# Will this change to a Trainium2 kernel pass its check?

The kernel runs 3 model parts in a row (unet, mamba780, pythia1b) on the 8 cores of one Trainium2 chip. It is written with Tile and Bass and kept as a source tree under src/, which a build step joins into one file. The check builds it, runs it in the instruction-level simulator with the race detector on, and compares the outputs with a reference. The source before the change passes.

## The change

~~~diff
--- a/src/common/kit.py
+++ b/src/common/kit.py
@@ -17,7 +17,7 @@
         self.pe, self.act, self.dve, self.pool = (tc.alloc_semaphore(f"{n}_at") for n in ("pe", "act", "dve", "pool"))
         self.par = [tc.alloc_semaphore(f"par{i}") for i in range(5)]
         self.ring = [tc.alloc_semaphore(f"ring{i}") for i in range(RING)]
-        self.sent, self.gone, self.settled = (tc.alloc_semaphore(n) for n in ("sent", "gone", "settled"))
+        self.sent, self.gone, self.rows, self.settled = (tc.alloc_semaphore(n) for n in ("sent", "gone", "rows", "settled"))
         self.recv = [tc.alloc_semaphore(f"recv{i}", fresh=True) for i in range(LANES)]
         self.credit = [tc.alloc_semaphore(f"credit{i}", fresh=True) for i in range(4)]
 def whole(tensor):
--- a/src/mamba/block.py
+++ b/src/mamba/block.py
@@ -14,10 +14,11 @@
     n = ssd.chunk(kit, n, 1, first)
     n = out.run(kit, n, 2, 7)
     n = ssd.values(kit, n, 1)
-    for b in (0, 1, 3):
-        n = handover.block(kit, n, b, (1, 2))
+    n = handover.block(kit, n, 0, (1, 2))
+    n = handover.block(kit, n, 1, (1, 2))
+    n = handover.block(kit, n, 3, (1, 2))
     g.wait_ge(s.act, n.act)
     exchange.grant(kit, 3, [m["Z0"], m["Z1"]])
     exchange.grant(kit, 0, [m["GP"]])
-    return n
+    return out.run(kit, n, 0, 0)
 
--- a/src/mamba/ssd.py
+++ b/src/mamba/ssd.py
@@ -4,7 +4,7 @@
 from src.mamba import proj
 from src.mamba.config import ORDER
 LANE = {2: 3, 0: 4, 1: 2}
-INSIDE, BEFORE, DECAY, TURNED = (0, 5, 0), (3, None, 2), (None, (1, 2), (1, 2)), (4, 4, 3)
+INSIDE, BEFORE, DECAY, TURNED = (0, 5, 0), (3, None, 2), (None, (1, 2), (1, 2)), (4, 4, 0)
 def wide(col):
     return col.unsqueeze(2).to_broadcast([128, 6, 64])
 def heads(ap):
--- a/src/pythia/attn.py
+++ b/src/pythia/attn.py
@@ -9,7 +9,7 @@
         pe.wait_ge(s.ring[load % 8], 16 * (load // 8 + 1))
     pe.wait_ge(s.par[4], 16 * PARAM_LOADS)
     for t in range(16):
-        pe.wait_ge(s.dve, ready - 15 + t)
+        pe.wait_ge(s.dve, ready)
         g = slice(32 * (t % 4), 32 * (t % 4) + 32)
         for ps, a, b in halves:
             pe.matmul(ps[g], m["hA"][:, t], m["pqkv"][:, t, a:b], start=t < 4, stop=t >= 12 and t % 4 != 0)
@@ -72,7 +72,7 @@
 def softmax(kit, n):
     nc, m, s = kit.nc, kit.m, kit.s
     v, sx, p = nc.vector, m["sx"], m["pr"][:, 0:129]
-    v.wait_ge(s.dve, n.dve - 1)
+    v.wait_ge(s.dve, n.dve)
     v.tensor_reduce(sx[:, 0:1], m["sall"][:, 0:129], AX.X, ALU.max, negate=True).then_inc(s.dve)
     v.wait_ge(s.dve, n.dve + 1)
     v.tensor_scalar_mul(sx[:, 1:2], sx[:, 0:1], 0.0625).then_inc(s.dve)
--- a/src/pythia/block.py
+++ b/src/pythia/block.py
@@ -1,30 +1,29 @@
 from src.mamba import out, ssd
 from src.pythia import attn, ffn, final, norm
 def project(kit, n):
-    ready, decayed = n.dve + 24, []
+    ready, decayed = n.dve + 12, []
     def decays(kit, n):
         decayed.append(ssd.decays(kit, n, 2))
         return decayed[0]
     n = norm.run(kit, n, decays)
     n = ssd.links(kit, n, 2, decayed[0].act)
     n = attn.project(kit, n, ready)
-    return ffn.up(kit, n, ready + 16), n
+    return ffn.up(kit, n, ready + 4), n
 def attend(kit, n, qkv, values):
     up = n
     n = ssd.quadratic(kit, n, 2, values, qkv.dve)
     inside = n.pe
     n = attn.combine(kit, n, qkv.act, qkv.dve)
     combined = n.dve
+    n = ffn.hidden(kit, n, up.act, up.dve)
+    hid = n.act - 1
     n = ssd.gated(kit, n, 2, inside)
     gated = n.dve
     n = attn.scores(kit, n, combined)
     scored = n.pe
+    n = attn.turn(kit, n, scored)
+    n = attn.softmax(kit, n)
     n = ssd.turned(kit, n, 2, gated)
-    n = attn.turn(kit, n, scored)
-    n = ffn.hidden(kit, n, up.act, up.dve)
-    hid = n.act - 1
-    n = attn.softmax(kit, n)
-    n = out.run(kit, n, 0, 0)
     ffn.down(kit, hid)
     n = attn.weighted(kit, n)
     n = attn.values(kit, n, n.dve)
--- a/src/pythia/ffn.py
+++ b/src/pythia/ffn.py
@@ -7,7 +7,7 @@
     for load in range(UP, UP + 4):
         pe.wait_ge(s.ring[load % 8], 16 * (load // 8 + 1))
     for t in range(16):
-        pe.wait_ge(s.dve, ready - 15 + t)
+        pe.wait_ge(s.dve, ready)
         g = slice(32 * (t % 4), 32 * (t % 4) + 32)
         for i in range(2):
             mm = pe.matmul(kit.ps[(3, 7)[i]][g], m["hM"][:, t], m["pup"][:, t, 512 * i : 512 * i + 512], start=t < 4, stop=t >= 12)
--- a/src/pythia/final.py
+++ b/src/pythia/final.py
@@ -1,4 +1,5 @@
 from src.common import exchange
+from src.common import pe as pe_warm
 from src.common.kit import ALU
 from src.pythia.config import FIRST
 def send(kit, n):
@@ -13,6 +14,7 @@
     ps = kit.ps[5][:, 0:384].rearrange("p (c t) -> p c t", c=16)
     for lo, hi in ((0, 12), (12, 16)):
         pe.matmul(ps[:, lo:hi], m["identb"], m["xs"][:, lo % 12 : lo % 12 + hi - lo, FIRST:], start=lo == 0, stop=False)
+    pe_warm.warm(kit, 4, 10)
     pe.wait_ge(s.recv[0], 128)
     for r in range(8):
         mm = pe.matmul(kit.ps[5][:, 0:384], m["identb"], m["GP"][:, r], start=False, stop=r == 7)
--- a/src/pythia/norm.py
+++ b/src/pythia/norm.py
@@ -47,7 +47,6 @@
             pe.wait_ge(s.pool, n.pool + 1)
         else:
             pe.wait_ge(s.dve, n.dve + 5)
-        pe_warm.warm(kit, 5, 6)
         mm = pe.matmul(rows[:, i], st[:, col : col + 1].to_broadcast([32, 128]), m["identf"][R, R], start=True, stop=True)
     mm.then_inc(s.pe)
     v.wait_ge(s.act, n.act + 1)
@@ -56,10 +55,13 @@
     v.wait_ge(s.dve, n.dve + 7)
     v.tensor_tensor(m["xh"], m["xh"], rows[:, 1:2].to_broadcast([128, 12, 32]), ALU.mult).then_inc(s.dve)
     v.wait_ge(s.dve, n.dve + 8)
-    for name, gain, shift in (("hA", GA, BA), ("hM", GM, BM)):
-        for t in range(16):
-            g, b = (m["pp"][:, i + t : i + t + 1] for i in (gain, shift))
-            v.tensor_scalar(m[name][:, t], m["xh"][:, t % 12], g, b, ALU.mult, ALU.add).then_inc(s.dve)
-    pe_warm.warm(kit, 5, 8)
-    return then._replace(pe=then.pe + 1, dve=n.dve + 40, pool=n.pool + 1)
+    for k, (name, gain, shift) in enumerate((("hA", GA, BA), ("hM", GM, BM))):
+        for lo, hi in ((0, 12), (12, 16)):
+            x, width = m["xh"][:, lo % 12 : lo % 12 + hi - lo], hi - lo
+            g, b = (m["pp"][:, i + lo : i + hi].unsqueeze(2).to_broadcast([128, width, 32]) for i in (gain, shift))
+            v.tensor_tensor(m["xgain"][:, lo:hi], x, g, ALU.mult).then_inc(s.dve)
+            v.wait_ge(s.dve, n.dve + 9 + 4 * k + lo // 6)
+            v.tensor_tensor(m[name][:, lo:hi], m["xgain"][:, lo:hi], b, ALU.add).then_inc(s.dve)
+    pe_warm.warm(kit, 5, 4)
+    return then._replace(pe=then.pe + 1, dve=n.dve + 16, pool=n.pool + 1)
 
--- a/src/pythia/plan.py
+++ b/src/pythia/plan.py
@@ -20,6 +20,7 @@
     ("xs", 192704, (128, 12, 32), BF16, P_LN, P_END),
     ("hA", 68800, (128, 16, 32), BF16, P_LN, P_QKV),
     ("hM", 69824, (128, 16, 32), BF16, P_LN, P_FF),
+    ("xgain", 40960, (128, 16, 32), F32, P_LN, P_LN),
     ("lst", 211968, (128, 32), F32, P_LN, P_LN),
     ("qkvp", 199616, (128, 3, 256), BF16, P_QKV, P_QKV),
     ("rt", 59392, (128, 4, 2, 32), F32, P_QKV, P_QKV),
--- a/src/schedule.py
+++ b/src/schedule.py
@@ -37,8 +37,10 @@
     return cache.turn(kit, n, range(6), (2, 6))
 def settle(kit, n):
     g, s = kit.nc.gpsimd, kit.s
-    for lane, count in ((6, 64), (5, 64), (7, 16), (0, 128)):
+    for lane, count in ((5, 64), (6, 64), (7, 16)):
         g.wait_ge(s.recv[lane], count)
+        g.sem_inc(s.rows, 1)
+    g.wait_ge(s.recv[0], 128)
     g.wait_ge(s.sent, n.sent)
     g.wait_ge(s.gone, 16 * GRANTS)
     for i in range(8):
@@ -60,7 +62,7 @@
             stream.hold(kit, s.pe, n.pe - proj.PE_END + group)
             at = pythia_weights.rest(kit, name, at)
         n = block.scan(kit, n)
-        values = n.pool - 4
+        values = n.pool - 5
         rows = n
         n, qkv = pythia_block.project(kit, n)
         stream.hold(kit, s.pe, qkv.pe)
@@ -71,9 +73,11 @@
         done[s.pool, rows.pool] = [m["y0n"]]
         done[s.act, n.act] = done[s.dve, n.dve] = [m["orow"]]
         done[s.pool, n.pool] = []
-        done[s.settled, 1] = [ap for name, ap in m.items() if name not in ("y0n", "orow")] + kit.ps
+        for i, b in enumerate((2, 0, 1)):
+            done[s.rows, i + 1] = [m[f"Z{b}"]]
+        done[s.settled, 1] = [ap for name, ap in m.items() if name not in ("y0n", "orow", "Z0", "Z1", "Z2")] + kit.ps
     handover.store(kit)
-    for b in range(3):
+    for b in (2, 0, 1):
         out.store(kit, b)
     kit.nc.sync.dma_start(out=kit.outs[2], in_=m["orow"])
 
--- a/src/unet/attn.py
+++ b/src/unet/attn.py
@@ -2,85 +2,86 @@
 from src.common import exchange
 from src.common.kit import ACT, ALU, AX, N
 from src.unet.config import BK, BQ, BV, WK, WQ, WV
-PE_AT, ACT_AT, DVE_AT = (8, 12, 17, 22, 26), (8, 11, 15, 19, 21), (6, 12, 18, 24, 28)
 PE_END, ACT_END, DVE_END = 31, 24, 32
-S_AT = (4, 7, 11, 15, 20)
-O_AT = (12, 17, 22, 26, 30)
-M_AT = (15 + 1, 20 + 1, 25, 29, 31)
-MOUT_AT = (15, 19, 21, 23, 24)
-P_AT = (3, 4, 7, 8, 10, 11, 13, 14, 17, 18)
-MAX_AT = (2, 3, 4, 5, 8, 9, 14, 15, 20, 21)
-def scores(kit, n, b):
-    nc, m, s = kit.nc, kit.m, kit.s
-    for h in range(2):
-        rows = slice(64 * h, 64 * h + 64)
-        mm = nc.tensor.matmul(kit.ps[(2 + h, 6 + h)[b % 2]], m["q"][rows, 128 * b : 128 * b + 128], m["km"][rows, b // 4], start=True, stop=True)
-    mm.then_inc(s.pe)
+S_AT, T_AT = (4, 6, 8, 10, 13), (11, 15, 19, 23, 27)
+O_AT, M_AT = (14, 18, 22, 26, 30), (17, 21, 25, 29, 31)
+P_AT = (3, 4, 6, 7, 9, 10, 11, 12, 14, 15)
+TOUT_ACT, MOUT_AT = (13, 16, 18, 20, 22), (17, 19, 21, 23, 24)
+MAX_AT = (2, 3, 4, 5, 6, 7, 9, 10, 12, 13)
+TOUT_DVE, OOUT_AT = (11, 17, 21, 25, 29), (16, 20, 24, 28, 32)
+def banks(b):
+    return (6, 7) if b % 2 else (2, 3)
 def project_pe(kit, n):
     nc, m, s = kit.nc, kit.m, kit.s
     pe = nc.tensor
     def weights(first):
         for load in range(first, first + 3):
             pe.wait_ge(s.ring[load % 8], 16 * (load // 8 + 1))
-    def tiles(bank, w, lo, rhs, width):
+    def tiles(bank, w, lo, rhs, width, first=False):
         for t in range(10):
-            if bank == 0:
+            if first:
                 pe.wait_ge(s.dve, n.dve - 9 + t)
             mm = pe.matmul(kit.ps[bank][:, 0:width], m[w][:, t, lo : lo + 128], rhs(t), start=t == 0, stop=t == 9)
         mm.then_inc(s.pe)
-    def values(b):
-        for t in range(10):
-            ps = kit.ps[6 + b // 2][:, 256 * (b % 2) : 256 * (b % 2) + 256]
-            mm = pe.matmul(ps, m["hp"][:, t, 2 + 128 * b : 130 + 128 * b], m["wv"][:, t], start=t == 0, stop=t == 9)
-        return mm
+    def values(i):
+        for b in (2 * i, 2 * i + 1):
+            for t in range(10):
+                ps = kit.ps[4 + i][:, 256 * (b % 2) : 256 * (b % 2) + 256]
+                mm = pe.matmul(ps, m["hp"][:, t, 2 + 128 * b : 130 + 128 * b], m["wv"][:, t], start=t == 0, stop=t == 9)
+        mm.then_inc(s.pe)
     h = lambda t: m["hp"][:, t, 2:514]
     weights(WK)
     pe.wait_ge(s.act, n.act)
-    tiles(0, "wk", 0, h, 512)
+    tiles(0, "wk", 0, h, 512, True)
     weights(WQ)
     tiles(1, "wq", 0, h, 512)
     weights(WV)
     weights(WV + 3)
     values(0)
-    values(1).then_inc(s.pe)
     pe.wait_ge(s.act, n.act + 1)
     pe.wait_ge(s.dve, n.dve + 1)
     scores(kit, n, 0)
-    values(2)
-    values(3).then_inc(s.pe)
+    values(1)
+    scores(kit, n, 1)
     weights(WK + 3)
-    tiles(4, "wk", 128, h, 512)
-    pe.wait_ge(s.act, n.act + 5)
-    scores(kit, n, 1)
+    tiles(0, "wk", 128, h, 512)
+    pe.wait_ge(s.act, n.act + P_AT[1])
+    scores(kit, n, 2)
     weights(WQ + 3)
     pe.wait_ge(s.pool, n.pool + 2)
-    tiles(5, "wq", 128, lambda t: m["hx"][:, t], 128)
+    tiles(1, "wq", 128, lambda t: m["hx"][:, t], 128)
+    pe.wait_ge(s.act, n.act + P_AT[3])
+    scores(kit, n, 3)
+def scores(kit, n, b):
+    nc, m, s = kit.nc, kit.m, kit.s
+    for h in range(2):
+        rows = slice(64 * h, 64 * h + 64)
+        mm = nc.tensor.matmul(kit.ps[banks(b)[h]], m["q"][rows, 128 * b : 128 * b + 128], m["km"][rows, b // 4], start=True, stop=True)
+    mm.then_inc(s.pe)
 def attend_pe(kit, n):
     nc, m, s = kit.nc, kit.m, kit.s
     pe = nc.tensor
     def turn_mix(b):
-        pe.wait_ge(s.dve, n.dve + DVE_AT[b] + (6 if b < 3 else 4))
+        pe.wait_ge(s.dve, n.dve + OOUT_AT[b])
         pe.transpose(kit.psb(4 + b % 2)[:, 512:640], m["mixn"][:, b], m["identb"]).then_inc(s.pe)
     for b in range(5):
         for h in range(2):
             pe.wait_ge(s.act, n.act + P_AT[2 * b + h])
-            if b:
-                pe.wait_ge(*((s.dve, n.dve + DVE_AT[b - 1] + 1) if h else (s.act, n.act + ACT_AT[b - 1] + 1)))
+            if h:
+                pe.wait_ge(s.dve, n.dve + (TOUT_DVE[b - 1] if b else 8))
+            else:
+                pe.wait_ge(s.act, n.act + (TOUT_ACT[b - 1] if b else 8))
             for r in range(4):
                 part = slice(128 * r, 128 * r + 128)
-                mm = pe.transpose(kit.psb(h)[:, part], m["p"][:, (2 * b + h) % 4, part], m["identb"])
+                mm = pe.transpose(kit.psb(h)[:, part], m["p"][:, 2 * b + h, part], m["identb"])
             mm.then_inc(s.pe)
-        if b < 3:
-            pe.wait_ge(s.act, n.act + P_AT[2 * b + 1])
-            if b == 2:
-                pe.wait_ge(s.dve, n.dve + 6)
-            scores(kit, n, b + 2)
-        if b:
+        if b == 0:
+            pe.wait_ge(s.act, n.act + P_AT[5])
+            scores(kit, n, 4)
+        else:
             turn_mix(b - 1)
-        if b == 1:
-            pe.wait_ge(s.dve, n.dve + 6)
         for h in range(2):
-            pe.wait_ge(*((s.dve, n.dve + DVE_AT[b] + 1) if h else (s.act, n.act + ACT_AT[b] + 1)))
+            pe.wait_ge(*((s.dve, n.dve + TOUT_DVE[b]) if h else (s.act, n.act + TOUT_ACT[b])))
             lo = 128 * (b // 4) + 64 * h
             for r in range(4):
                 lhs = m["pT"][:, (2 * b + h) % 4, 128 * r : 128 * r + 128]
@@ -92,16 +93,15 @@
     a = nc.scalar
     def key(i, group):
         a.wait_ge(s.pe, n.pe + group)
-        a.activation(m["km"][:, i], kit.ps[4 * i], ACT.Identity, bias=m["po"][:, BK, i : i + 1]).then_inc(s.act)
+        a.activation(m["km"][:, i], kit.ps[0], ACT.Identity, bias=m["po"][:, BK, i : i + 1]).then_inc(s.act)
     def value(i, group):
         a.wait_ge(s.pe, n.pe + group)
-        a.copy(m["va"][:, 2 * i : 2 * i + 2].rearrange("p b c -> p (b c)"), kit.ps[6 + i]).then_inc(s.act)
+        a.copy(m["va"][:, 2 * i : 2 * i + 2].rearrange("p b c -> p (b c)"), kit.ps[4 + i]).then_inc(s.act)
     def exps(b):
-        for h in range(2):
-            u = 2 * b + h
+        sm = m["smax"]
+        for u in (2 * b, 2 * b + 1):
             a.wait_ge(s.dve, n.dve + MAX_AT[u])
-            sm = m["smax"]
-            a.activation(m["p"][:, u % 4], kit.ps[(2 + h, 6 + h)[b % 2]], ACT.Exp, bias=sm[:, u : u + 1], accum_out=sm[:, 10 + u : 11 + u]).then_inc(s.act)
+            a.activation(m["p"][:, u], kit.ps[banks(b)[u % 2]], ACT.Exp, bias=sm[:, u : u + 1], accum_out=sm[:, 10 + u : 11 + u]).then_inc(s.act)
     def mixed(b):
         a.wait_ge(s.pe, n.pe + M_AT[b])
         a.activation(m["hs"][:, 128 * b : 128 * b + 128], kit.psb(4 + b % 2)[:, 512:640], ACT.Identity, bias=m["po"][:, BV, b // 4 : b // 4 + 1]).then_inc(s.act)
@@ -109,15 +109,17 @@
     value(0, 3)
     exps(0)
     value(1, 5)
-    key(1, 6)
     exps(1)
+    key(1, 7)
+    exps(2)
+    exps(3)
     a.wait_ge(s.sent, n.sent)
     for b in range(5):
-        a.wait_ge(s.pe, n.pe + PE_AT[b] + 1)
+        a.wait_ge(s.pe, n.pe + T_AT[b])
         a.copy(m["pT"][:, 2 * b % 4], kit.psb(0)[:, 0:512]).then_inc(s.act)
-        if b < 3:
-            exps(b + 2)
-        if b:
+        if b == 0:
+            exps(4)
+        else:
             mixed(b - 1)
     mixed(4)
 def run_dve(kit, n):
@@ -126,25 +128,25 @@
     def query(i, group):
         v.wait_ge(s.pe, n.pe + group)
         width = (512, 128)[i]
-        v.tensor_scalar(m["q"][:, 512 * i : 512 * i + width], kit.ps[(1, 5)[i]][:, 0:width], m["po"][:, BQ, i : i + 1], 0.125, ALU.add, ALU.mult).then_inc(s.dve)
+        v.tensor_scalar(m["q"][:, 512 * i : 512 * i + width], kit.ps[1][:, 0:width], m["po"][:, BQ, i : i + 1], 0.125, ALU.add, ALU.mult).then_inc(s.dve)
     def maxima(b):
         v.wait_ge(s.pe, n.pe + S_AT[b])
         for h in range(2):
             u = 2 * b + h
-            v.tensor_reduce(sm[:, u : u + 1], kit.ps[(2 + h, 6 + h)[b % 2]], AX.X, ALU.max, negate=True).then_inc(s.dve)
+            v.tensor_reduce(sm[:, u : u + 1], kit.ps[banks(b)[h]], AX.X, ALU.max, negate=True).then_inc(s.dve)
     query(0, 2)
-    maxima(0)
-    maxima(1)
-    query(1, 8)
+    for b in range(3):
+        maxima(b)
+    query(1, 9)
+    maxima(3)
     for b in range(5):
-        at = n.dve + DVE_AT[b] + (3 if b < 3 else 1)
-        v.wait_ge(s.pe, n.pe + PE_AT[b] + 2)
+        v.wait_ge(s.pe, n.pe + T_AT[b] + 1)
         v.tensor_copy(m["pT"][:, (2 * b + 1) % 4], kit.psb(1)[:, 0:512]).then_inc(s.dve)
-        if b < 3:
-            maxima(b + 2)
+        if b == 0:
+            maxima(4)
         v.wait_ge(s.pe, n.pe + O_AT[b])
         v.reciprocal(sm[:, 20 + 2 * b : 22 + 2 * b], sm[:, 10 + 2 * b : 12 + 2 * b]).then_inc(s.dve)
-        v.wait_ge(s.dve, at + 1)
+        v.wait_ge(s.dve, n.dve + OOUT_AT[b] - 2)
         for h in range(2):
             cols = slice(64 * h, 64 * h + 64)
             v.tensor_scalar_mul(m["mixn"][:, b, cols], kit.ps[4 + b % 2][:, cols], sm[:, 20 + 2 * b + h : 21 + 2 * b + h]).then_inc(s.dve)
@@ -155,7 +157,7 @@
     exchange.grant(kit, 1, [m["Gm"]])
     for lo in (0, 5):
         g.tensor_copy(m["hx"][:, lo : lo + 5], m["hp"][:, lo : lo + 5, bass.ds(block * 128 + 2, 128)]).then_inc(s.pool)
-    g.wait_ge(s.pe, n.pe + 8)
+    g.wait_ge(s.pe, n.pe + 9)
     exchange.grant(kit, 2, [m["G0"]])
     g.wait_ge(s.credit[1], 16)
     for lane, (b, lo, hi) in enumerate(((1, 0, 256), (3, 256, 512), (4, 512, 640)), 2):
--- a/src/unet/plan.py
+++ b/src/unet/plan.py
@@ -4,7 +4,7 @@
 ROWS = [
     ("c1", 0, (128, 30, 160), BF16, U_IN, U_C1),
     ("c2", 9600, (128, 30, 160), BF16, U_IN, U_C2),
-    ("G", 19200, (128, 10, 512), BF16, U_IN, U_QKV),
+    ("G", 19200, (128, 10, 512), BF16, U_IN, U_C2),
     ("wq", 30720, (128, 10, 256), BF16, U_IN, U_QKV),
     ("wk", 35840, (128, 10, 256), BF16, U_IN, U_QKV),
     ("wv", 40960, (128, 10, 256), BF16, U_IN, U_QKV),
@@ -34,7 +34,7 @@
     ("q", 0, (128, 640), BF16, U_QKV, U_AT),
     ("km", 1280, (128, 2, 512), BF16, U_QKV, U_AT),
     ("va", 3328, (128, 4, 256), BF16, U_QKV, U_AT),
-    ("p", 5376, (128, 4, 512), BF16, U_AT, U_AT),
+    ("p", 15360, (128, 10, 512), BF16, U_AT, U_AT),
     ("pT", 9472, (128, 4, 512), BF16, U_AT, U_AT),
     ("mixn", 13568, (128, 5, 128), BF16, U_AT, U_O),
     ("smax", 14848, (128, 40), F32, U_AT, U_AT),
~~~

## Review

The new settle order, the rows semaphore and the narrower settled list decide when stores may read Z tiles. What do the lines of src/schedule.py show about settle, done and the order of stores?

~~~text
$ cat -n src/schedule.py | sed -n '1,80p'
1	from src.common import consts, exchange, pe, stream
2	from src.common.kit import N
3	from src.mamba import block, handover, out, prenorm, proj
4	from src.mamba import plan as mamba_plan
5	from src.mamba import weights as mamba_weights
6	from src.pythia import block as pythia_block
7	from src.pythia import cache, norm
8	from src.pythia import plan as pythia_plan
9	from src.pythia import weights as pythia_weights
10	from src.pythia.config import END, OUT, V
11	from src.unet import attn, conv, intake, output, weights
12	from src.unet import plan as unet_plan
13	GRANTS = 8
14	ROWS = [*consts.ROWS, *unet_plan.ROWS, *mamba_plan.ROWS, *pythia_plan.ROWS]
15	def early_loads(kit):
16	    recv = kit.s.recv
17	    weights.convs(kit)
18	    stream.hold(kit, recv[2], 64)
19	    weights.projections(kit, "kq")
20	    stream.hold(kit, recv[2], 112)
21	    weights.projections(kit, "v")
22	    at = mamba_weights.run(kit)
23	    stream.hold(kit, recv[4], 16)
24	    pythia_weights.cache(kit, "pK", at)
25	    stream.hold(kit, recv[5], 48)
26	    pythia_weights.cache(kit, "pV", V)
27	    pythia_weights.first(kit)
28	def unet(kit, n):
29	    n = consts.build(kit, n)
30	    early_loads(kit)
31	    n = intake.run(kit, n)
32	    n = conv.first(kit, n, mamba_weights.params)
33	    n = conv.second(kit, n, pythia_weights.parameters)
34	    n = attn.run(kit, n)
35	    pe.warm(kit, 2, 16)
36	    n = output.run(kit, n)
37	    return cache.turn(kit, n, range(6), (2, 6))
38	def settle(kit, n):
39	    g, s = kit.nc.gpsimd, kit.s
40	    for lane, count in ((6, 64), (5, 64), (7, 16), (0, 128)):
41	        g.wait_ge(s.recv[lane], count)
42	    g.wait_ge(s.sent, n.sent)
43	    g.wait_ge(s.gone, 16 * GRANTS)
44	    for i in range(8):
45	        g.wait_ge(s.ring[i], 16 * ((END - 1 - i) // 8 + 1))
46	    g.sem_inc(s.settled, 1)
47	def run(kit):
48	    s, m, done = kit.s, kit.m, {}
49	    with kit.tc.tile_critical(name="all", done=done):
50	        n = unet(kit, N())
51	        turned = n.pe
52	        n = norm.setup(kit, n, 4)
53	        n = prenorm.setup(kit, n)
54	        pe.warm(kit, 1, 20)
55	        n = block.project(kit, n)
56	        stream.hold(kit, s.pe, turned)
57	        at = pythia_weights.rest(kit, "pwo", OUT)
58	        at = pythia_weights.rest(kit, "pdB", at)
59	        for name, group in (("pdA", 8), ("pdC", 17)):
60	            stream.hold(kit, s.pe, n.pe - proj.PE_END + group)
61	            at = pythia_weights.rest(kit, name, at)
62	        n = block.scan(kit, n)
63	        values = n.pool - 4
64	        rows = n
65	        n, qkv = pythia_block.project(kit, n)
66	        stream.hold(kit, s.pe, qkv.pe)
67	        pythia_weights.rest(kit, "pdD", at)
68	        n = pythia_block.attend(kit, n, qkv, values)
69	        settle(kit, n)
70	        done[s.act, rows.act] = [m["y0n"]]
71	        done[s.pool, rows.pool] = [m["y0n"]]
72	        done[s.act, n.act] = done[s.dve, n.dve] = [m["orow"]]
73	        done[s.pool, n.pool] = []
74	        done[s.settled, 1] = [ap for name, ap in m.items() if name not in ("y0n", "orow")] + kit.ps
75	    handover.store(kit)
76	    for b in range(3):
77	        out.store(kit, b)
78	    kit.nc.sync.dma_start(out=kit.outs[2], in_=m["orow"])
~~~

src/schedule.py line 40 settled lanes 6, 5, 7 and 0, and lines 70 to 74 release y0n, orow and the rest; the change releases Z0, Z1 and Z2 on rows. The previous lines listed the order of the schedule and left out how Z tiles are sent and received. What do the lines of src/mamba/out.py show about Z tiles, lanes, waits and banks?

~~~text
$ cat -n src/mamba/out.py | sed -n '1,80p'
1	from src.common import exchange
2	from src.common.kit import ALU, AX
3	from src.common.arena import F32
4	from src.mamba.config import COLS, EPS, WO
5	from src.mamba.ssd import LANE
6	GATHERED = {2: 32, 0: 32, 1: 144}
7	ZLANE = {2: 5, 0: 6, 1: 7}
8	def run(kit, n, b, bank):
9	    nc, m, s = kit.nc, kit.m, kit.s
10	    v, pe, g = nc.vector, nc.tensor, nc.gpsimd
11	    Y, r, ps = m[f"Y{b}"], m["mrs"][:, b], kit.ps[bank][:, 0:COLS]
12	    v.wait_ge(s.recv[LANE[b]], GATHERED[b])
13	    sums = Y[:, :, 384:386].bitcast(F32).rearrange("p r one -> p (r one)")
14	    v.tensor_reduce(r[:, 0:1], sums, AX.X, ALU.add).then_inc(s.dve)
15	    v.wait_ge(s.dve, n.dve + 1)
16	    v.tensor_scalar(r[:, 0:1], r[:, 0:1], 1.0 / 3072.0, EPS, ALU.mult, ALU.add).then_inc(s.dve)
17	    g.wait_ge(s.dve, n.dve + 2)
18	    g.tensor_tensor(r[:, 1:2], r[:, 0:1], m["mhalf"], ALU.pow).then_inc(s.pool)
19	    pe.wait_ge(s.recv[LANE[b]], GATHERED[b])
20	    pe.wait_ge(s.ring[WO % 8], 16 * (WO // 8 + 1))
21	    pe.wait_ge(s.dve, n.dve)
22	    pe.wait_ge(s.act, n.act)
23	    for k in range(24):
24	        lhs = Y[:, k // 3, 128 * (k % 3) : 128 * (k % 3) + 128]
25	        mm = pe.matmul(ps, lhs, m["mwo"][:, k], start=k == 0, stop=k == 23)
26	    mm.then_inc(s.pe)
27	    v.wait_ge(s.pool, n.pool + 1)
28	    v.wait_ge(s.pe, n.pe + 1)
29	    v.scalar_tensor_tensor(m["yo"][:, b], ps, r[:, 1:2], m["xres"][:, b], ALU.mult, ALU.add).then_inc(s.dve)
30	    g.wait_ge(*((s.credit[2], 32) if b == 2 else (s.credit[3], 16)))
31	    g.wait_ge(s.dve, n.dve + 3)
32	    exchange.send(kit, ZLANE[b], m[f"Z{b}"], m["yo"][:, b])
33	    return n._replace(pe=n.pe + 1, dve=n.dve + 3, pool=n.pool + 1, sent=n.sent + 16)
34	def store(kit, b):
35	    kit.nc.sync.dma_start(out=kit.outs[1][128 * b : 128 * b + 128], in_=kit.m[f"Z{b}"].rearrange("p r c -> p (r c)"))
~~~

src/mamba/out.py lines 21, 22 and 30 make out.run wait for n.dve, n.act and credit[3] (credit[2] for block 2), and line 25 writes the bank it is passed. What do the lines of src/mamba/ssd.py show about banks, tiles and counts of turned, gated, values and quadratic?

~~~text
$ cat -n src/mamba/ssd.py | sed -n '1,80p'
1	from src.common import exchange
2	from src.common.arena import F32
3	from src.common.kit import ACT, ALU
4	from src.mamba import proj
5	from src.mamba.config import ORDER
6	LANE = {2: 3, 0: 4, 1: 2}
7	INSIDE, BEFORE, DECAY, TURNED = (0, 5, 0), (3, None, 2), (None, (1, 2), (1, 2)), (4, 4, 3)
8	def wide(col):
9	    return col.unsqueeze(2).to_broadcast([128, 6, 64])
10	def heads(ap):
11	    return ap.rearrange("p (h e) -> p h e", h=6)
12	def states(kit, n):
13	    nc, m, s = kit.nc, kit.m, kit.s
14	    v = nc.vector
15	    nc.tensor.wait_ge(s.act, n.act)
16	    nc.tensor.wait_ge(s.dve, n.dve)
17	    for b in range(2):
18	        mm = nc.tensor.matmul(kit.ps[6 + b][:, 0:384], m["pn"][:, b], m["vde"][:, b], start=True, stop=True)
19	    mm.then_inc(s.pe)
20	    v.wait_ge(s.pe, n.pe + 1)
21	    v.tensor_tensor(heads(m["t1"]), heads(kit.ps[6][:, 0:384]), wide(m["ec"][:, 1]), ALU.mult).then_inc(s.dve)
22	    v.wait_ge(s.dve, n.dve + 1)
23	    v.tensor_tensor(m["H"][:, 1], m["t1"], kit.ps[7][:, 0:384], ALU.add).then_inc(s.dve)
24	    nc.scalar.wait_ge(s.dve, n.dve + 1)
25	    nc.scalar.copy(m["H"][:, 0], kit.ps[6][:, 0:384]).then_inc(s.act)
26	    return n._replace(pe=n.pe + 1, act=n.act + 1, dve=n.dve + 2)
27	def values(kit, n, b):
28	    g, m, s = kit.nc.gpsimd, kit.m, kit.s
29	    g.tensor_tensor(heads(m["vdt"][:, b]), heads(m["vT"][:, b]), wide(m["dt"][:, b]), ALU.mult).then_inc(s.pool)
30	    proj.skip(kit, b, slice(0, 384), 0, 6)
31	    return n._replace(pool=n.pool + 2)
32	def decays(kit, n, i):
33	    s, b = kit.s, ORDER[i]
34	    kit.nc.tensor.wait_ge(s.act, n.act)
35	    kit.nc.tensor.wait_ge(s.dve, n.dve)
36	    proj.decays(kit, DECAY[i], b)
37	    kit.nc.scalar.wait_ge(s.dve, n.dve)
38	    proj.fades(kit, n, b, (1, 2), DECAY[i])
39	    return n._replace(pe=n.pe + 2, act=n.act + 6)
40	def links(kit, n, i, act):
41	    proj.links(kit, ORDER[i], i % 2, act - 6)
42	    return n._replace(dve=n.dve + 6)
43	def quadratic(kit, n, i, values_at, links_at):
44	    nc, m, s = kit.nc, kit.m, kit.s
45	    pe, b = nc.tensor, ORDER[i]
46	    inside = kit.ps[INSIDE[i]][:, 0:384]
47	    pe.wait_ge(s.pool, values_at)
48	    pe.wait_ge(s.dve, links_at)
49	    pe.matmul(inside, m["identb"], m["vs"][:, b], start=True, stop=False)
50	    for h in range(6):
51	        part = slice(64 * h, 64 * h + 64)
52	        mm = pe.matmul(inside[:, part], m["lk"][:, i % 2, h], m["vdt"][:, b, part], start=False, stop=h == 5)
53	    mm.then_inc(s.pe)
54	    if b:
55	        pe.matmul(kit.ps[BEFORE[i]][:, 0:384], m["uS"][:, 4, 128 * b : 128 * b + 128], m["H"][:, b - 1], start=True, stop=True).then_inc(s.pe)
56	    return n._replace(pe=n.pe + (2 if b else 1))
57	def gated(kit, n, i, group):
58	    v, m, s = kit.nc.vector, kit.m, kit.s
59	    b = ORDER[i]
60	    inside = kit.ps[INSIDE[i]][:, 0:384]
61	    v.wait_ge(s.pe, group)
62	    if b:
63	        v.tensor_tensor(heads(m["t1"]), heads(kit.ps[BEFORE[i]][:, 0:384]), wide(m["elr"][:, b]), ALU.mult).then_inc(s.dve)
64	        v.wait_ge(s.dve, n.dve + 1)
65	        v.tensor_tensor(m["t1"], m["t1"], inside, ALU.add).then_inc(s.dve)
66	        v.wait_ge(s.dve, n.dve + 2)
67	        v.tensor_tensor(m["yb"], m["t1"], m["sz"][:, b], ALU.mult).then_inc(s.dve)
68	    else:
69	        v.tensor_tensor(m["yb"], inside, m["sz"][:, b], ALU.mult).then_inc(s.dve)
70	    return n._replace(dve=n.dve + (3 if b else 1))
71	def turned(kit, n, i, gated_at):
72	    nc, m, s = kit.nc, kit.m, kit.s
73	    pe, v, g, b = nc.tensor, nc.vector, nc.gpsimd, ORDER[i]
74	    ys = m["ys"][:, i]
75	    nc.scalar.wait_ge(s.dve, gated_at)
76	    nc.scalar.activation(m["t1"], m["yb"], ACT.Square, accum_out=ys[:, 384:386].bitcast(F32)).then_inc(s.act)
77	    pe.wait_ge(s.dve, gated_at)
78	    ps = kit.psb(TURNED[i])
79	    for k in range(3):
80	        mm = pe.transpose(ps[:, 128 * k : 128 * k + 128], m["yb"][:, k::3], m["identb"])
~~~

The diff adds xgain at byte 40960 with the phase P_LN. What do the lines of src/pythia/plan.py show about tiles that overlap the bytes from 40960 to 43008 and about the phases?

~~~text
$ cat -n src/pythia/plan.py | sed -n '1,60p'
1	from src.common.arena import BF16, F32, M_SSD, P_AT, P_END, P_FF, P_LN, P_QKV, U_IN, U_O
2	C = 206848
3	T = 40960
4	ROWS = [
5	    ("pK", 86144, (128, 24, 256), BF16, U_IN, U_O),
6	    ("pV", 98432, (128, 24, 256), BF16, U_IN, P_AT),
7	    ("pqkv", 110720, (128, 16, 768), BF16, U_IN, P_QKV),
8	    ("pup", 135296, (128, 16, 1024), BF16, U_IN, P_FF),
9	    ("KT", 15360, (128, 24, 2, 128), BF16, U_O, P_AT),
10	    ("pwo", 86144, (128, 2, 2048), BF16, M_SSD, P_FF),
11	    ("pdB", 94336, (128, 1, 2048), BF16, M_SSD, P_FF),
12	    ("pdA", 51200, (128, 2, 2048), BF16, M_SSD, P_FF),
13	    ("pdC", 60608, (128, 2, 2048), BF16, M_SSD, P_FF),
14	    ("pdD", 110720, (128, 3, 2048), BF16, P_AT, P_FF),
15	    ("prows", C, (128, 128), BF16, U_IN, P_LN),
16	    ("brow", C + 256, (1, 768), BF16, U_IN, P_QKV),
17	    ("cs", C + 1792, (128, 2, 32), BF16, U_IN, P_QKV),
18	    ("pp", C + 1920, (128, 112), F32, U_O, P_END),
19	    ("xh", 3072, (128, 12, 32), F32, P_LN, P_LN),
20	    ("xs", 192704, (128, 12, 32), BF16, P_LN, P_END),
21	    ("hA", 68800, (128, 16, 32), BF16, P_LN, P_QKV),
22	    ("hM", 69824, (128, 16, 32), BF16, P_LN, P_FF),
23	    ("lst", 211968, (128, 32), F32, P_LN, P_LN),
24	    ("qkvp", 199616, (128, 3, 256), BF16, P_QKV, P_QKV),
25	    ("rt", 59392, (128, 4, 2, 32), F32, P_QKV, P_QKV),
26	    ("qT", 4608, (128, 2, 32), BF16, P_QKV, P_AT),
27	    ("s32", 4736, (128, 32), F32, P_QKV, P_AT),
28	    ("prod", 4864, (128, 2, 32), F32, P_QKV, P_AT),
29	    ("qkvT", 39936, (128, 6, 32), F32, P_QKV, P_AT),
30	    ("pTb", 40704, (128, 32), BF16, P_AT, P_AT),
31	    ("mixT", 40768, (128, 2, 32), BF16, P_AT, P_FF),
32	    ("sx", 40896, (32, 8), F32, P_AT, P_AT),
33	    ("sall", 70848, (32, 132), F32, P_AT, P_AT),
34	    ("pr", 68800, (32, 132), F32, P_AT, P_AT),
35	    ("upS", T, (128, 1024), BF16, P_QKV, P_FF),
36	    ("dsb", T + 2048, (128, 2048), BF16, P_FF, P_FF),
37	    ("pre", 3072, (128, 8, 32), F32, P_AT, P_FF),
38	    ("hid", 4096, (128, 8, 32), BF16, P_AT, P_FF),
39	    ("part", 59392, (128, 16, 24), BF16, P_END, P_END),
40	    ("fin", 3072, (128, 16, 24), BF16, P_END, P_END),
41	    ("orow", T, (24, 2048), BF16, P_END, P_END),
42	    ("bsum", C + 2368, (128, 16), F32, U_O, P_END),
43	    ("GP", 33792, (128, 8, 384), BF16, P_LN, P_END),
44	]
~~~

The open hazards are p over c2 and G, xgain at 40960, bank 0 for turned and out.run against ffn.down, values at n.pool - 5, and rows. Which banks and waits do the lines of src/pythia/ffn.py show for up, hidden and down?

~~~text
$ cat -n src/pythia/ffn.py | sed -n '1,60p'
1	from src.common.kit import ACT, ALU
2	from src.pythia.config import BU, DOWN, FIRST, OUT, UP
3	BANKS = (1, 2, 3, 7)
4	def up(kit, n, ready):
5	    nc, m, s = kit.nc, kit.m, kit.s
6	    pe = nc.tensor
7	    for load in range(UP, UP + 4):
8	        pe.wait_ge(s.ring[load % 8], 16 * (load // 8 + 1))
9	    for t in range(16):
10	        pe.wait_ge(s.dve, ready - 15 + t)
11	        g = slice(32 * (t % 4), 32 * (t % 4) + 32)
12	        for i in range(2):
13	            mm = pe.matmul(kit.ps[(3, 7)[i]][g], m["hM"][:, t], m["pup"][:, t, 512 * i : 512 * i + 512], start=t < 4, stop=t >= 12)
14	    mm.then_inc(s.pe)
15	    nc.vector.wait_ge(s.pe, n.pe + 1)
16	    nc.vector.tensor_copy(m["upS"][:, 0:512], kit.ps[3]).then_inc(s.dve)
17	    nc.scalar.wait_ge(s.pe, n.pe + 1)
18	    nc.scalar.copy(m["upS"][:, 512:1024], kit.ps[7]).then_inc(s.act)
19	    return n._replace(pe=n.pe + 1, act=n.act + 1, dve=n.dve + 1)
20	def hidden(kit, n, act, dve):
21	    nc, m, s = kit.nc, kit.m, kit.s
22	    ps = kit.ps[1][:, 0:256]
23	    nc.tensor.wait_ge(s.act, act)
24	    nc.tensor.wait_ge(s.dve, dve)
25	    for k in range(8):
26	        mm = nc.tensor.matmul(ps[:, 32 * k : 32 * k + 32], m["upS"][:, 128 * k : 128 * k + 128], m["sel4b"], start=True, stop=True)
27	    mm.then_inc(s.pe)
28	    bias = m["pp"][:, BU : BU + 8].unsqueeze(2).to_broadcast([128, 8, 32])
29	    nc.vector.wait_ge(s.pe, n.pe + 1)
30	    nc.vector.tensor_tensor(m["pre"], ps.rearrange("p (k t) -> p k t", k=8), bias, ALU.add).then_inc(s.dve)
31	    nc.scalar.wait_ge(s.dve, n.dve + 1)
32	    nc.scalar.activation(m["hid"], m["pre"], ACT.Gelu_apprx_tanh).then_inc(s.act)
33	    nc.scalar.activation(m["sx"][:, 4:5], m["mhalf"][0:32], ACT.Exp).then_inc(s.act)
34	    return n._replace(pe=n.pe + 1, act=n.act + 2, dve=n.dve + 1)
35	def product(kit, i, lhs, rhs, last):
36	    g = slice(32 * (i % 4), 32 * (i % 4) + 32)
37	    for k, bank in enumerate(BANKS):
38	        mm = kit.nc.tensor.matmul(kit.ps[bank][g], lhs, rhs[:, 512 * k : 512 * k + 512], start=i < 4, stop=last)
39	    return mm
40	def down(kit, act):
41	    pe, m, s = kit.nc.tensor, kit.m, kit.s
42	    for load in range(DOWN, DOWN + 4):
43	        pe.wait_ge(s.ring[load % 8], 16 * (load // 8 + 1))
44	    pe.wait_ge(s.act, act)
45	    rows = [m[name][:, k] for name, count in (("pdA", 2), ("pdB", 1), ("pdC", 2), ("pdD", 3)) for k in range(count)]
46	    for k in range(8):
47	        product(kit, k, m["hid"][:, k], rows[k], k in (6, 7))
48	def attended(kit, n, dve):
49	    nc, m, s = kit.nc, kit.m, kit.s
50	    pe = nc.tensor
51	    pe.wait_ge(s.ring[OUT % 8], 16 * (OUT // 8 + 1))
52	    pe.wait_ge(s.dve, dve)
53	    for e in range(2):
54	        mm = product(kit, 8 + e, m["mixT"][:, e], m["pwo"][:, e], True)
55	    mm.then_inc(s.pe)
56	    for k, bank in enumerate(BANKS):
57	        out = m["dsb"][:, 512 * k : 512 * k + 512]
58	        engine = (nc.vector, nc.scalar)[k % 2]
59	        engine.wait_ge(s.pe, n.pe + 1)
60	        (nc.scalar.copy(out, kit.ps[bank]).then_inc(s.act) if k % 2 else nc.vector.tensor_copy(out, kit.ps[bank]).then_inc(s.dve))
~~~

The diff reorders attend in src/pythia/block.py. What do its lines show about the tail of attend after attn.values?

~~~text
$ cat -n src/pythia/block.py | sed -n '1,50p'
1	from src.mamba import out, ssd
2	from src.pythia import attn, ffn, final, norm
3	def project(kit, n):
4	    ready, decayed = n.dve + 24, []
5	    def decays(kit, n):
6	        decayed.append(ssd.decays(kit, n, 2))
7	        return decayed[0]
8	    n = norm.run(kit, n, decays)
9	    n = ssd.links(kit, n, 2, decayed[0].act)
10	    n = attn.project(kit, n, ready)
11	    return ffn.up(kit, n, ready + 16), n
12	def attend(kit, n, qkv, values):
13	    up = n
14	    n = ssd.quadratic(kit, n, 2, values, qkv.dve)
15	    inside = n.pe
16	    n = attn.combine(kit, n, qkv.act, qkv.dve)
17	    combined = n.dve
18	    n = ssd.gated(kit, n, 2, inside)
19	    gated = n.dve
20	    n = attn.scores(kit, n, combined)
21	    scored = n.pe
22	    n = ssd.turned(kit, n, 2, gated)
23	    n = attn.turn(kit, n, scored)
24	    n = ffn.hidden(kit, n, up.act, up.dve)
25	    hid = n.act - 1
26	    n = attn.softmax(kit, n)
27	    n = out.run(kit, n, 0, 0)
28	    ffn.down(kit, hid)
29	    n = attn.weighted(kit, n)
30	    n = attn.values(kit, n, n.dve)
31	    n = ffn.attended(kit, n, n.dve)
32	    n = final.send(kit, n)
33	    n = out.run(kit, n, 1, 0)
34	    return final.finish(kit, n)
~~~

values changes from n.pool - 4 to n.pool - 5 at line 63 of src/schedule.py. How many pool increments do the lines of src/mamba/handover.py show per block, and which tiles and banks do they touch?

~~~text
$ cat -n src/mamba/handover.py | sed -n '1,45p'
1	from concourse import bass
2	from src.mamba.config import COLS
3	def block(kit, n, b, banks):
4	    nc, m, s = kit.nc, kit.m, kit.s
5	    a, g = nc.scalar, nc.gpsimd
6	    y = m["y0n"][:, b, 0:1280].rearrange("p (r x) -> p r x", x=160)
7	    nc.tensor.wait_ge(s.act, n.act)
8	    nc.tensor.wait_ge(s.dve, n.dve)
9	    if b == 3:
10	        nc.tensor.wait_ge(s.recv[6], 48)
11	    for half in range(2):
12	        for k in range(5):
13	            out = kit.psb(banks[half])[:, 128 * k : 128 * k + 128]
14	            mm = nc.tensor.transpose(out, m["G0"][:, 5 * half + k, 128 * b : 128 * b + 128], m["identb"])
15	        mm.then_inc(s.pe)
16	    first, second = (kit.psb(i)[:, 0:640].rearrange("p (t k) -> p t k", k=128) for i in banks)
17	    a.wait_ge(s.pe, n.pe + 1)
18	    a.copy(y[:, 0:5, 0:128], first).then_inc(s.act)
19	    a.wait_ge(s.pe, n.pe + 2)
20	    a.copy(y[:, 5:8, 0:128], second[:, 0:3]).then_inc(s.act)
21	    for i in range(2):
22	        a.copy(y[:, :, 128 + 16 * i : 144 + 16 * i], second[:, 3 + i].rearrange("p (r k) -> p r k", r=8)).then_inc(s.act)
23	    n = n._replace(pe=n.pe + 2, act=n.act + 4)
24	    if b == 3:
25	        return n
26	    g.wait_ge(s.act, n.act)
27	    g.tensor_copy(m["y0n"][:, b, 1280:1536], m["y0n"][:, b, 0:256]).then_inc(s.pool)
28	    g.wait_ge(s.pool, n.pool + 1)
29	    g.tensor_copy(m["xres"][:, b], m["y0n"][:, b, bass.ds(kit.core["gpsimd"] * COLS, COLS)]).then_inc(s.pool)
30	    return n._replace(pool=n.pool + 2)
31	def store(kit):
32	    out = kit.outs[0].rearrange("(b p) c -> p b c", p=128)
33	    kit.nc.sync.dma_start(out=out, in_=kit.m["y0n"][:, :, 0:1280])
~~~

The diff adds xgain at 40960 and moves out.run into scan. What do the lines of src/mamba/plan.py show about tiles over bytes 40960 to 43008 and about G0, Z0, Z1, Z2, Y0 and yo?

~~~text
$ cat -n src/mamba/plan.py | sed -n '1,80p'
1	from src.common.arena import BF16, F32, M_OUT, M_PRE, M_PROJ, M_SSD, P_AT, P_END, U_IN, U_O
2	D = 168064
3	S = 5120
4	V = 69824
5	C = 209312
6	ROWS = [
7	    ("mz", 51200, (128, 12, 392), BF16, U_IN, M_PROJ),
8	    ("mu", 60608, (128, 12, 384), BF16, U_IN, M_PROJ),
9	    ("mpg", V, (128, 12, 256), BF16, U_IN, M_PROJ),
10	    ("mwo", 76928, (128, 24, 192), BF16, U_IN, M_OUT),
11	    ("G0", 30720, (128, 10, 512), BF16, U_O, M_SSD),
12	    ("y0n", D, (128, 4, 1536), BF16, M_SSD, P_END),
13	    ("xg", D + 12288, (128, 12, 384), BF16, M_PRE, M_PROJ),
14	    ("up", D + 21504, (128, 5, 388), BF16, M_PROJ, M_PROJ),
15	    ("uS", D + 25408, (128, 5, 384), BF16, M_PROJ, P_AT),
16	    ("sz", D + 29248, (128, 3, 384), BF16, M_PROJ, P_AT),
17	    ("rbc", D + 31552, (128, 384), F32, M_PRE, M_PROJ),
18	    ("t1", D + 33088, (128, 384), F32, M_SSD, P_AT),
19	    ("yb", D + 34624, (128, 384), BF16, M_SSD, P_AT),
20	    ("sqb", 40960, (128, 10, 384), BF16, M_PRE, M_PRE),
21	    ("dup", D, (128, 384), BF16, M_PRE, M_PRE),
22	    ("dg", 0, (128, 20, 128), BF16, M_PRE, M_PROJ),
23	    ("gob", 50912, (128, 3), BF16, U_IN, P_AT),
24	    ("mrows", 50560, (128, 128), BF16, U_IN, M_PRE),
25	    ("pm", S, (128, 36), F32, M_PRE, P_AT),
26	    ("rst", S + 160, (128, 3), F32, M_PRE, M_PROJ),
27	    ("mrs", S + 192, (128, 3, 2), F32, M_OUT, P_AT),
28	    ("dtb", 50816, (128, 6), BF16, U_IN, M_PROJ),
29	    ("alog", 50848, (128, 6), BF16, U_IN, M_PROJ),
30	    ("skp", 50880, (128, 6), BF16, U_IN, P_AT),
31	    ("aneg", S + 320, (128, 6), F32, M_PRE, M_PROJ),
32	    ("wts", S + 352, (128, 10), BF16, M_PRE, M_PRE),
33	    ("dx", S + 384, (128, 3, 6), F32, M_PROJ, M_PROJ),
34	    ("dl", S + 480, (128, 3, 6), F32, M_PROJ, M_PROJ),
35	    ("dt", S + 576, (128, 3, 6), F32, M_PROJ, P_AT),
36	    ("dA", S + 672, (128, 3, 6), F32, M_PROJ, M_SSD),
37	    ("lr", S + 768, (128, 3, 6), F32, M_PROJ, M_SSD),
38	    ("nlr", S + 864, (128, 3, 6), F32, M_PROJ, P_AT),
39	    ("elr", S + 960, (128, 3, 6), F32, M_PROJ, P_AT),
40	    ("dte", S + 1056, (128, 3, 6), F32, M_PROJ, M_SSD),
41	    ("ec", S + 1152, (128, 3, 6), F32, M_PROJ, P_AT),
42	    ("dAb", C, (128, 2, 18), BF16, M_PROJ, P_AT),
43	    ("trib", C + 96, (128, 128), BF16, U_IN, P_AT),
44	    ("vT", S + 1312, (128, 3, 384), BF16, M_PROJ, P_AT),
45	    ("vdt", S + 3616, (128, 3, 384), BF16, M_PROJ, P_AT),
46	    ("vs", S + 5920, (128, 3, 384), BF16, M_PROJ, P_AT),
47	    ("fd", S + 8224, (128, 6, 128), BF16, M_PROJ, P_AT),
48	    ("lk", 47136, (128, 2, 6, 128), BF16, M_PROJ, P_AT),
49	    ("vde", V, (128, 2, 384), BF16, M_SSD, M_SSD),
50	    ("pn", V + 1536, (128, 2, 128), BF16, M_SSD, M_SSD),
51	    ("gT", V + 2048, (128, 3, 128), BF16, M_SSD, P_AT),
52	    ("H", V + 2816, (128, 2, 384), BF16, M_SSD, P_AT),
53	    ("ys", V + 4352, (128, 3, 400), BF16, M_SSD, P_AT),
54	    ("Y2", 40960, (128, 8, 386), BF16, M_PROJ, M_OUT),
55	    ("Y0", D + 12288, (128, 8, 386), BF16, M_SSD, P_AT),
56	    ("Y1", D + 18464, (128, 8, 386), BF16, M_SSD, P_AT),
57	    ("xres", C + 352, (128, 3, 192), BF16, M_SSD, P_AT),
58	    ("yo", C + 1504, (128, 3, 192), BF16, M_SSD, P_AT),
59	    ("Z2", 27648, (128, 8, 192), BF16, M_OUT, P_END),
60	    ("Z0", 30720, (128, 8, 192), BF16, M_OUT, P_END),
61	    ("Z1", 0, (128, 8, 192), BF16, M_OUT, P_END),
62	]
~~~

The Z tiles and Y2 lie in src/mamba/plan.py lines 54 to 61, and line 3 of src/pythia/ffn.py leaves bank 0 out: Y2 ends at M_OUT, and down uses banks 1, 2, 3 and 7. The diff rewrites the U-Net attention and moves p to byte 15360. Hazards left include p over G and KT. Who touches G, c2, KT and p in src, and where?

~~~text
$ grep -rnE 'm\["(G|c2|KT|p|xgain)"\]|"(G|c2|KT)"|warm\(|m\[name\]|m\[f"' src
src/mamba/proj.py:121:    flat = lambda name: m[name].rearrange("p b h -> p (b h)")
src/mamba/proj.py:172:    flat = lambda name: m[name].rearrange("p b h -> p (b h)")
src/mamba/ssd.py:89:    exchange.send(kit, LANE[b], m[f"Y{b}"].bitcast(F32), ys[:, 0:386].bitcast(F32))
src/mamba/out.py:11:    Y, r, ps = m[f"Y{b}"], m["mrs"][:, b], kit.ps[bank][:, 0:COLS]
src/mamba/out.py:32:    exchange.send(kit, ZLANE[b], m[f"Z{b}"], m["yo"][:, b])
src/mamba/out.py:35:    kit.nc.sync.dma_start(out=kit.outs[1][128 * b : 128 * b + 128], in_=kit.m[f"Z{b}"].rearrange("p r c -> p (r c)"))
src/pythia/norm.py:50:        pe_warm.warm(kit, 5, 6)
src/pythia/norm.py:62:            v.tensor_scalar(m[name][:, t], m["xh"][:, t % 12], g, b, ALU.mult, ALU.add).then_inc(s.dve)
src/pythia/norm.py:63:    pe_warm.warm(kit, 5, 8)
src/pythia/attn.py:55:            pe.matmul(out[:, t : t + 1], m["KT"][:, b, e], m["qT"][:, e, t : t + 1], start=e == 0, stop=e == 1)
src/pythia/plan.py:9:    ("KT", 15360, (128, 24, 2, 128), BF16, U_O, P_AT),
src/pythia/weights.py:5:    return stream.issue(kit, at, [(kit.m[name], src.rearrange("b one r e -> r (b one) e"))])
src/pythia/weights.py:16:    return stream.issue(kit, at, [(m[name], src[name])])
src/pythia/ffn.py:45:    rows = [m[name][:, k] for name, count in (("pdA", 2), ("pdB", 1), ("pdC", 2), ("pdD", 3)) for k in range(count)]
src/pythia/cache.py:4:    flat = m["KT"].rearrange("p b e r -> p (b e r)")
src/schedule.py:35:    pe.warm(kit, 2, 16)
src/schedule.py:54:        pe.warm(kit, 1, 20)
src/common/consts.py:26:        v.memset(m[name], value).then_inc(s.dve)
src/common/groupnorm.py:27:    pe_warm.warm(kit, idle, 4)
src/common/pe.py:1:def warm(kit, bank, count):
src/unet/intake.py:70:    pe_warm.warm(kit, 1, 20)
src/unet/intake.py:74:    exchange.grant(kit, 0, [m["G"]])
src/unet/attn.py:71:                mm = pe.transpose(kit.psb(h)[:, part], m["p"][:, (2 * b + h) % 4, part], m["identb"])
src/unet/attn.py:104:            a.activation(m["p"][:, u % 4], kit.ps[(2 + h, 6 + h)[b % 2]], ACT.Exp, bias=sm[:, u : u + 1], accum_out=sm[:, 10 + u : 11 + u]).then_inc(s.act)
src/unet/plan.py:6:    ("c2", 9600, (128, 30, 160), BF16, U_IN, U_C2),
src/unet/plan.py:7:    ("G", 19200, (128, 10, 512), BF16, U_IN, U_QKV),
src/unet/conv.py:48:    w, row = m[name], m[name.replace("c", "crow")]
src/unet/conv.py:61:    pe_warm.warm(kit, IDLE[rnd - 1], 4)
src/unet/conv.py:88:    pe_warm.warm(kit, IDLE[rnd - 1], 16)
src/unet/conv.py:98:    exchange.grant(kit, 0, [kit.m["G"]])
src/unet/conv.py:102:    n = run(kit, n, 2, "c2", C2, True)
src/unet/weights.py:20:    dst, loads = kit.m[name], []
src/unet/weights.py:32:    conv(kit, "c2", C2)
src/unet/share.py:23:    send_main(kit, rnd, i, kit.m["G"][:, :, lo:hi], kit.m["hs"][:, lo:hi])
src/unet/share.py:26:    send_rem(kit, rnd, i, kit.m["G"][:, :, lo:hi], kit.m["hr"][:, lo:hi])
src/unet/share.py:34:            v.tensor_scalar(m["hp"][:, t, 2 + lo : 2 + hi], m["G"][:, t, lo:hi], af[:, t, 0:1], af[:, t, 1:2], ALU.mult, ALU.add).then_inc(s.dve)
~~~

The grep put the writes of KT behind src/pythia/cache.py line 4 and a read of G behind src/unet/share.py line 34. Which engines do the lines of src/pythia/cache.py show writing KT, and after which waits?

~~~text
$ cat -n src/pythia/cache.py | sed -n '1,30p'
1	from src.pythia.config import K
2	def turn(kit, n, groups, banks):
3	    nc, m, s = kit.nc, kit.m, kit.s
4	    flat = m["KT"].rearrange("p b e r -> p (b e r)")
5	    nc.tensor.wait_ge(s.ring[K % 8], 16 * (K // 8 + 1))
6	    nc.tensor.wait_ge(s.act, n.act)
7	    nc.tensor.wait_ge(s.dve, n.dve)
8	    for i, group in enumerate(groups):
9	        ps = kit.psb(banks[i % 2])
10	        if i >= 2:
11	            nc.tensor.wait_ge(*((s.dve, n.dve + i // 2) if i % 2 else (s.act, n.act + i // 2)))
12	        for k in range(8):
13	            b, e = divmod(8 * group + k, 2)
14	            mm = nc.tensor.transpose(ps[:, 128 * k : 128 * k + 128], m["pK"][:, b, 128 * e : 128 * e + 128], m["identb"])
15	        mm.then_inc(s.pe)
16	        engine = nc.vector if i % 2 else nc.scalar
17	        engine.wait_ge(s.pe, n.pe + i + 1)
18	        out = flat[:, 1024 * group : 1024 * group + 1024]
19	        (nc.vector.tensor_copy(out, ps).then_inc(s.dve) if i % 2 else nc.scalar.copy(out, ps).then_inc(s.act))
20	    k = len(groups)
21	    return n._replace(pe=n.pe + k, act=n.act + (k + 1) // 2, dve=n.dve + k // 2)
~~~

p now lies at 15360 to 25600 and overlaps G from 19200. Which engine do the lines of src/unet/share.py show reading G, on which counts and after which receive waits?

~~~text
$ cat -n src/unet/share.py | sed -n '1,45p'
1	from src.common import exchange
2	from src.common.kit import ACT, ALU
3	from src.unet.config import SPLIT
4	COUNT = (32, 64, 112)
5	CHUNKS = (0, 2, 4, 7, 10)
6	def parts(rnd):
7	    return (0, SPLIT[rnd]), (SPLIT[rnd], 512)
8	def chunk(t):
9	    return 1 + (t >= 2) + (t >= 4) + (t >= 7)
10	def send_main(kit, rnd, lane, dst, src):
11	    (exchange.send_woven if rnd < 2 else exchange.send)(kit, lane, dst[:, 0:8], src)
12	def send_rem(kit, rnd, lane, dst, src):
13	    if rnd < 2:
14	        exchange.send_woven(kit, lane, dst[:, 8:10], src)
15	    else:
16	        exchange.send_rem(kit, lane, dst, src)
17	def affine(kit, rnd):
18	    aff, dst = kit.m["aff"][:, rnd], kit.m["AF"][:, rnd]
19	    send_main(kit, rnd, 2, dst, aff[:, 0])
20	    send_rem(kit, rnd, 2, dst, aff[0:32, 1])
21	def main(kit, rnd, i):
22	    lo, hi = parts(rnd)[i]
23	    send_main(kit, rnd, i, kit.m["G"][:, :, lo:hi], kit.m["hs"][:, lo:hi])
24	def rem(kit, rnd, i):
25	    lo, hi = parts(rnd)[i]
26	    send_rem(kit, rnd, i, kit.m["G"][:, :, lo:hi], kit.m["hr"][:, lo:hi])
27	def normalize(kit, n, rnd):
28	    v, m, s = kit.nc.vector, kit.m, kit.s
29	    af = m["AF"][:, rnd]
30	    v.wait_ge(s.recv[2], COUNT[rnd])
31	    for i, (lo, hi) in enumerate(parts(rnd)):
32	        v.wait_ge(s.recv[i], COUNT[rnd])
33	        for t in range(10):
34	            v.tensor_scalar(m["hp"][:, t, 2 + lo : 2 + hi], m["G"][:, t, lo:hi], af[:, t, 0:1], af[:, t, 1:2], ALU.mult, ALU.add).then_inc(s.dve)
35	    return n._replace(dve=n.dve + 20)
36	def silu(kit, n, rnd):
37	    a, m, s = kit.nc.scalar, kit.m, kit.s
38	    for i, (lo, hi) in enumerate(parts(rnd)):
39	        for c in range(4):
40	            a.wait_ge(s.dve, n.dve - 20 + 10 * i + CHUNKS[c + 1])
41	            tiles = m["hp"][:, CHUNKS[c] : CHUNKS[c + 1], 2 + lo : 2 + hi]
42	            a.activation(tiles, tiles, ACT.Silu).then_inc(s.act)
43	    return n._replace(act=n.act + 8)
~~~

share.py line 34 reads G on vector only within normalize, and cache.py writes KT after waits for act and dve. The diff hides a few lines of attend_pe between its hunks. What do lines 60 to 90 of src/unet/attn.py before the change show about the matmuls on banks 4 and 5 and the increments per block?

~~~text
$ cat -n src/unet/attn.py | sed -n '60,90p'
60	    pe = nc.tensor
61	    def turn_mix(b):
62	        pe.wait_ge(s.dve, n.dve + DVE_AT[b] + (6 if b < 3 else 4))
63	        pe.transpose(kit.psb(4 + b % 2)[:, 512:640], m["mixn"][:, b], m["identb"]).then_inc(s.pe)
64	    for b in range(5):
65	        for h in range(2):
66	            pe.wait_ge(s.act, n.act + P_AT[2 * b + h])
67	            if b:
68	                pe.wait_ge(*((s.dve, n.dve + DVE_AT[b - 1] + 1) if h else (s.act, n.act + ACT_AT[b - 1] + 1)))
69	            for r in range(4):
70	                part = slice(128 * r, 128 * r + 128)
71	                mm = pe.transpose(kit.psb(h)[:, part], m["p"][:, (2 * b + h) % 4, part], m["identb"])
72	            mm.then_inc(s.pe)
73	        if b < 3:
74	            pe.wait_ge(s.act, n.act + P_AT[2 * b + 1])
75	            if b == 2:
76	                pe.wait_ge(s.dve, n.dve + 6)
77	            scores(kit, n, b + 2)
78	        if b:
79	            turn_mix(b - 1)
80	        if b == 1:
81	            pe.wait_ge(s.dve, n.dve + 6)
82	        for h in range(2):
83	            pe.wait_ge(*((s.dve, n.dve + DVE_AT[b] + 1) if h else (s.act, n.act + ACT_AT[b] + 1)))
84	            lo = 128 * (b // 4) + 64 * h
85	            for r in range(4):
86	                lhs = m["pT"][:, (2 * b + h) % 4, 128 * r : 128 * r + 128]
87	                mm = pe.matmul(kit.ps[4 + b % 2][:, 64 * h : 64 * h + 64], lhs, m["va"][:, r, lo : lo + 64], start=r == 0, stop=r == 3)
88	        mm.then_inc(s.pe)
89	    turn_mix(4)
90	def run_act(kit, n):
~~~

Those lines show that lines 82 to 88 add one pe increment per block. The open point is how the library treats done. Does the run confirm that the changed kernel passes?

## Verdict

1. U-Net attention gets new counts, ten p slots and values on banks 4 and 5. Program order gives pe 31, act 24 and dve 32, and each new table matches it. The first transposes of attend_pe rewrite banks 0 and 1 after act 8 and dve 8.
2. p (15360 to 25600) covers part of G. share.py line 34 reads G on vector, and exps waits for later dve counts. KT is copied after turns behind n.act and n.dve (cache.py lines 6, 7).
3. G0 covers wq and wk. Its grant waits for pe 9, the second wq group; wk ended at 7.
4. xgain (40960) covers the start of Y2, whose matmuls precede the vector engine's wait for pe at out.py line 28. Norm gives dve 8 + 8 = 16, so hA is ready at 12 and hM at 16.
5. out.run for block 0 adds one pool increment: 2 + 2 + 1 = 5, as values says. Grant 3 precedes its credit wait.
6. turned uses bank 0 after gated; ffn.down uses banks 1, 2, 3, 7. out.py lines 21 and 22 protect later bank 0.
7. rows counts lanes 5, 6, 7 as Z2, Z0, Z1, the order of done.
8. The heaviest risk is step 2, closed by those dve waits. Open: the library's treatment of done; it likely accepts rows like act.

Forecast: passes.

## The check

~~~text
tile_stack_unet_mamba780_pythia1b.py: 36 modules, 1863 lines
Relative error of output 0 in the simulator: 3.719e-03
Relative error of output 1 in the simulator: 5.310e-03
Relative error of output 2 in the simulator: 6.141e-03
1 passed
~~~

## What the pass rests on

The run answered that the changed kernel passes, with three relative errors below 7e-03. The review names bank 0 for the third turned as a choice that keeps ffn.down apart from the vector reads in turned, as src/pythia/ffn.py line 44 waits for hid alone on act. Does the race detector report these accesses once the third turned uses bank 3 again?

Bank 0 for the third turned keeps the transposed yb apart from banks 1, 2, 3 and 7 of ffn.down. In the new order ffn.down directly follows turned on the tensor engine and waits for ring loads and for hid on act, an earlier activation than the reads in question. With bank 3 nothing orders the first product of ffn.down after the three tensor_scalar_mul reads of that bank on vector. The matmul should overwrite the bank beside those reads, so the race detector should report a write and read on bank 3.

~~~diff
--- a/src/mamba/ssd.py
+++ b/src/mamba/ssd.py
@@ -4,7 +4,7 @@
 from src.mamba import proj
 from src.mamba.config import ORDER
 LANE = {2: 3, 0: 4, 1: 2}
-INSIDE, BEFORE, DECAY, TURNED = (0, 5, 0), (3, None, 2), (None, (1, 2), (1, 2)), (4, 4, 0)
+INSIDE, BEFORE, DECAY, TURNED = (0, 5, 0), (3, None, 2), (None, (1, 2), (1, 2)), (4, 4, 3)
 def wide(col):
     return col.unsqueeze(2).to_broadcast([128, 6, 64])
 def heads(ap):
~~~

The race detector likely stops the run with a RaceCondition on PSUM bank 3, between a matmul of ffn.down at line 38 of src/pythia/ffn.py and a tensor_scalar_mul in turned of src/mamba/ssd.py.

~~~text
tile_stack_unet_mamba780_pythia1b.py: 36 modules, 1863 lines
E   concourse.bass_interp.WorkerRaceCondition: Worker process crashed during simulation: 1 (exit code 1), 2 (exit code 1), 3 (exit code 1), 4 (exit code 1), 5 (exit code 1), 6 (exit code 1), 7 (exit code 1), 8 (exit code 1)
E   Worker 1 raised bass_rust.PsumBankConflict: PSUM bank conflict (core 0): DVE READ(bank3) and the earlier PE WRITE(bank3) both use PSUM bank 3, partitions 0-31, and nothing orders them: the earlier instruction is PE instruction #1085 and engine DVE is only synchronized with PE instructions through #1066. Two engines may not access one 2048-byte PSUM bank within the same 32-partition quadrant at the same time, reads included and whether or not their bytes overlap (here partitions 0-31 on PE and 0-127 on DVE): the bank is one single-ported RAM per partition and the hardware does not arbitrate. On trn2 the NEFF runs to completion and NRT reports TRAINIUM_NC_ERROR_TYPE_PSUM_COLLISION (NRT_EXEC_COMPLETED_WITH_ERR, code 1004), a colliding read can return corrupted data and a colliding Activation or DVE write is mostly dropped; measured for every pairing of a PE write, an Activation read or write and a DVE read or write in one block, clean across quadrants and across banks. Order the two with a semaphore wait, or put them on different banks. (neuron-cc's scheduler fences such pairs, in a
E   Prior Instruction I-2662 :  PE Matmult out=[dt.float32@bank3_set:[[512, 32], [1, 512]]] in=[dt.bfloat16@timed_kernel/pdC_205_set+3072:[[4096, 128], [1, 512]], dt.bfloat16@timed_kernel/hid_231_set+128:[[256, 128], [1, 32]]] start_tensor_calc=False stop_tensor_calc=False tile_size=(128, 32) tile_position=(0, 0)  layer=timed_kernel
E   Current Instruction I-2632 : DVE TensorScalarPtr wait:S[pe_at]>=114 out=[dt.bfloat16@timed_kernel/ys_188_set+800:[[1200, 128], [1, 128]]] in=[dt.bfloat16@bank3_set:[[1024, 128], [1, 128]], dt.bfloat16@timed_kernel/gob_158_set:[[3, 128], [1, 1]]] op0=AluOpType.mult reverse0=False op1=AluOpType.bypass reverse1=False apply_transpose=False is_tensor_scalar_addr=False is_scalar_tensor_tensor=False is_tensor_tensor_scan=False negate_second_output=False  update:S[dve_at]++1 layer=timed_kernel
E   Prior WRITE AP: PhysicalAccessPattern(ap=[[512, 32], [1, 512]], offset=0, dtype=dt.float32, dynamic_ap_info=None, memref='bank3', memsetref='bank3_set', shape_register=None, bass_ap=None)
E   Current READ AP: PhysicalAccessPattern(ap=[[1024, 128], [1, 128]], offset=0, dtype=dt.bfloat16, dynamic_ap_info=None, memref='bank3', memsetref='bank3_set', shape_register=None, bass_ap=None)
E   Prior Instruction Traceback:
E     File "test_sim_stack_unet_mamba780_pythia1b.py", line 1161, in test_tile_stack_unet_mamba780_pythia1b
E       _rtest()
E     File "test_sim_stack_unet_mamba780_pythia1b.py", line 867, in test_tile_stack_unet_mamba780_pythia1b
E       _ret = tile_stack_unet_mamba780_pythia1b_kernel(tc, ins, outs)
E     File "src/main.py:10, in tile_stack_unet_mamba780_pythia1b_kernel
E       schedule__run(kit)
E     File "src/schedule.py:70, in schedule__run
E       n = pythia_block__attend(kit, n, qkv, values)
E     File "src/pythia/block.py:27, in pythia_block__attend
E       pythia_ffn__down(kit, hid)
E     File "src/pythia/ffn.py:47, in pythia_ffn__down
E       pythia_ffn__product(kit, k, m["hid"][:, k], rows[k], k in (6, 7))
E     File "src/pythia/ffn.py:38, in pythia_ffn__product
E       mm = kit.nc.tensor.matmul(kit.ps[bank][g], lhs, rhs[:, 512 * k : 512 * k + 512], start=i < 4, stop=last)
E   Current Instruction Traceback:
E     File "test_sim_stack_unet_mamba780_pythia1b.py", line 1161, in test_tile_stack_unet_mamba780_pythia1b
E       _rtest()
E     File "test_sim_stack_unet_mamba780_pythia1b.py", line 867, in test_tile_stack_unet_mamba780_pythia1b
E       _ret = tile_stack_unet_mamba780_pythia1b_kernel(tc, ins, outs)
E     File "src/main.py:10, in tile_stack_unet_mamba780_pythia1b_kernel
E       schedule__run(kit)
E     File "src/schedule.py:70, in schedule__run
E       n = pythia_block__attend(kit, n, qkv, values)
E     File "src/pythia/block.py:26, in pythia_block__attend
E       n = mamba_ssd__turned(kit, n, 2, gated)
E     File "src/mamba/ssd.py:85, in mamba_ssd__turned
E       v.tensor_scalar_mul(ys[:, part], ps[:, part], m["gob"][:, k : k + 1]).then_inc(s.dve)
E   (The other workers' errors are in this exception's `raised`, and on stderr.)
1 failed
~~~

## Why

In the changed attend of src/pythia/block.py, ffn.down directly follows ssd.turned on the tensor engine. By src/pythia/ffn.py it waits for ring loads and for hid through s.act, and for no dve count; ffn.hidden now precedes turned, so hid does not stand for turned's vector reads. TURNED in src/mamba/ssd.py gives the third turned bank 0, outside BANKS (1, 2, 3, 7). With bank 3 alone restored, worker 1 raised PsumBankConflict: nothing ordered a matmul of ffn.down and a DVE read of turned on bank 3. The runs do not isolate the other edits.

Bank 3 failed where ffn.down directly followed turned without a wait covering its vector reads; it held before the change, with ffn.hidden and out.run (tensor wait for n.dve) between them, and bank 0 held in the changed version.

Read before the verdict: src/schedule.py:1-80, src/mamba/out.py:1-80, src/mamba/ssd.py:1-80, src/pythia/plan.py:1-60, src/pythia/ffn.py:1-60, src/pythia/block.py:1-50, src/mamba/handover.py:1-45, src/mamba/plan.py:1-80, src/pythia/cache.py:1-30, src/unet/share.py:1-45, src/unet/attn.py:60-90.
